# Will this change to a Trainium2 kernel pass its check?

The kernel runs 3 model parts in a row (opt350, modernb, gemma1b) on the 8 cores of one Trainium2 chip. It is written with Tile and Bass and kept as a source tree under src/, which a build step joins into one file. The check builds it, runs it in the instruction-level simulator with the race detector on, and compares the outputs with a reference. The source before the change passes.

## The change

~~~diff
--- /dev/null
+++ b/src/common/colnorm.py
@@ -0,0 +1,36 @@
+from concourse import mybir
+ALU = mybir.AluOpType
+Square = mybir.ActivationFunctionType.Square
+def sum_tiles(cx, bank, src, ready):
+    pe = cx.pe
+    pe.see(*ready)
+    tiles = src.shape[1]
+    for j in range(tiles):
+        last = pe.eng.matmul(bank, lhsT=cx.ones[:], rhs=src[:, j, :], start=j == 0, stop=j == tiles - 1)
+    return pe.tick(last)
+def power(cx, ms, rstd, src, count, eps, ready):
+    dve, pool = cx.dve, cx.pool
+    dve.see(*ready)
+    pool.see(dve.tick(dve.eng.tensor_scalar(ms, src, 1.0 / count, eps, op0=ALU.mult, op1=ALU.add)))
+    return pool.tick(pool.eng.tensor_tensor(rstd, ms, cx.mhalf[:, 0:ms.shape[-1]], ALU.pow))
+def norm_tiles(cx, t, out, v, gain, eps, bank, ready):
+    pe, act, dve = cx.pe, cx.act, cx.dve
+    tiles, n = v.shape[1], v.shape[2]
+    act.see(*ready)
+    rounded = act.tick(act.eng.copy(t.vb[:], v))
+    mark = sum_tiles(cx, bank[:, 0:n], t.vb[:], [rounded])
+    dve.see(rounded)
+    dve.do(dve.eng.tensor_copy(t.c[:], v))
+    dve.see(mark)
+    mean = bank[:, 0:n].unsqueeze(1).to_broadcast([128, tiles, n])
+    c = dve.tick(dve.eng.scalar_tensor_tensor(t.c[:], mean, -1.0 / (128 * tiles), t.c[:], op0=ALU.mult, op1=ALU.add))
+    act.see(c)
+    mark = act.tick(act.eng.activation(t.sqb[:], t.c[:], Square))
+    dve.see(c)
+    dve.tick(dve.eng.tensor_tensor(t.cg[:], t.c[:], gain.unsqueeze(2).to_broadcast([128, tiles, n]), ALU.mult))
+    mark = sum_tiles(cx, bank[:, n:2 * n], t.sqb[:], [mark])
+    rstd = power(cx, t.ms[:, 0:n], t.rstd[:, 0:n], bank[:, n:2 * n], 128 * tiles, eps, [mark])
+    dve.see(rstd, dve.last())
+    wide = t.rstd[:, 0:n].unsqueeze(1).to_broadcast([128, tiles, n])
+    return dve.tick(dve.eng.tensor_tensor(out, t.cg[:], wide, ALU.mult))
+
--- a/src/common/consts.py
+++ b/src/common/consts.py
@@ -11,7 +11,7 @@
     cx.odd = m.place("odd", "const", 1536, [96, 48])
     cx.vrows = m.place("vrows", "const", 1664, [128, 128])
     cx.vcols = m.place("vcols", "const", 1920, [128, 128], F32)
-    cx.mhalf = m.place("mhalf", "const", 7424, [128, 16], F32)
+    cx.mhalf = m.place("mhalf", "const", 9760, [128, 48], F32)
     return [cx.ident, cx.ones, cx.ident32, cx.ones32, cx.odd, cx.vrows, cx.mhalf]
 def diagonal(cx, t, rows, cols, step=1, first=0):
     pool = cx.pool
--- a/src/modernb/enter.py
+++ b/src/modernb/enter.py
@@ -8,7 +8,7 @@
     gain = columns(cx, name).unsqueeze(2).to_broadcast([128, KT, OWN])
     return lane.tick(lane.eng.tensor_tensor(out, bank.rearrange("p (j c) -> p j c", j=KT), gain, ALU.mult))
 def enter(cx, t, y0, ready, duo):
-    dve = cx.dve
+    act, dve = cx.act, cx.dve
     st = Stats(cx.stat, 96, 2, at=16)
     parts = [(y0[:, 0:384], ready[0]), (y0[:, 384:D], ready[1])]
     rstd, _ = row_stats(cx, st, parts, EPS)
@@ -17,5 +17,9 @@
     bank = duo[:, 0:KT * OWN]
     full = turn_rows(cx, bank, lambda j: t.h[:, j * 128:(j + 1) * 128], KT, OWN, cx.odd[:], [mark])
     dve.see(full)
-    return gained(cx, dve, t.hT[:], bank, "modernb_g_a")
+    mark = gained(cx, dve, t.hT[:], bank, "modernb_g_a")
+    full = turn_rows(cx, duo[:, 512:512 + KT * OWN], lambda j: y0[:, j * 128:(j + 1) * 128], KT, OWN, cx.odd[:], [])
+    act.see(full)
+    t.xT_mark = act.tick(act.eng.copy(t.xT[:].rearrange("p j c -> p (j c)"), duo[:, 512:512 + KT * OWN]))
+    return mark
 
--- a/src/modernb/layer.py
+++ b/src/modernb/layer.py
@@ -11,8 +11,9 @@
     m.tables = bands.load_turns(cx, m)
     m.built = bands.build(cx, m, m.edge)
     cx.dve.tick(cx.dve.eng.memset(m.v[:, :, :, 64:65], 1.0))
-def constants(cx, m):
+def constants(cx, m, first):
     with section(cx, "modernb_constants"):
+        first()
         cx.read_pids(cx.act)
         r, duo = cx.ring.take(cx.pe)
         cx.ring.give(r, bands.finish(cx, m, m.edge, m.built, m.tables, duo))
@@ -30,17 +31,17 @@
     with section(cx, "modernb_keys"):
         r, duo = cx.ring.take(cx.pe)
         mark = enter(cx, m, y0, ready, duo)
-        cx.ring.give(r, mark)
+        cx.ring.give(r, mark, m.xT_mark)
         meanwhile()
         qkv.keys_values(cx, m, m.w, [mark], [])
 def queries(cx, m):
     with section(cx, "modernb_queries"):
         m.q_mark = qkv.queries(cx, m, m.w)
-def windows(cx, m, y0, acc):
+def windows(cx, m, acc):
     with section(cx, "modernb_windows"):
         m.pad = cx.pool.tick(cx.pool.eng.memset(m.pT[:, 1152:1216], 0.0))
         m.opened = scores.open_scores(cx, m, [])
-        open_sum(cx, acc, y0, [])
+        open_sum(cx, m, acc, [])
         m.kv_free = [window.cut(cx, cx.dve, m, 0, 6), window.cut(cx, cx.act, m, 6, 6)]
 def attention(cx, m, acc):
     with section(cx, "modernb_attention") as body:
@@ -50,16 +51,16 @@
         aug = scores.shift(cx, m)
         p = close_probs(cx, m, probs, aug)
         mixT = mix(cx, m, [*p, *v, m.pad])
-        marks = add_heads(cx, m, m.w, acc, [mixT])
-        m.heads_free = marks[1]
+        m.heads_free = add_heads(cx, m, m.w, acc, [mixT])
+        m.h2_mark = second_norm(cx, m, acc, m.heads_free)
         body.free([m.heads_free], m.wo)
-        m.h2_mark = second_norm(cx, m, acc, marks)
-def feed(cx, m, acc, meanwhile):
+def feed(cx, m, acc):
     with section(cx, "modernb_mlp") as body:
         hid = mlp.gate_up(cx, m, m.w, [m.h2_mark])
         m.up_free = cx.pe.last()
         body.free([m.up_free], m.wgate, m.wup)
-        meanwhile()
-        y1 = mlp.down(cx, m, m.w, acc, hid)
-        mlp.pick(cx, m, y1)
+        m.y_mark = mlp.down(cx, m, m.w, acc, hid)
+def out(cx, m):
+    with section(cx, "modernb_out"):
+        mlp.turn_out(cx, m, [m.y_mark])
 
--- a/src/modernb/mlp.py
+++ b/src/modernb/mlp.py
@@ -1,6 +1,6 @@
 from concourse import mybir
 from src.modernb.config import HT, KT, OWN
-from src.modernb.project import CUTS, bank
+from src.modernb.project import N
 ALU = mybir.AluOpType
 Gelu = mybir.ActivationFunctionType.Gelu_apprx_tanh
 GROUPS = ((0, 5), (5, 9))
@@ -32,28 +32,27 @@
 def down(cx, t, w, acc, ready):
     pe, act, dve = cx.pe, cx.act, cx.dve
     pe.see(w["wdown"])
-    marks = []
-    for n in (0, 1):
-        for m in range(HT):
-            if n == 0 and m in (0, 5):
-                pe.see(ready[m // 5])
-            last = pe.eng.matmul(bank(acc, n), lhsT=t.hidT[:, m, :], rhs=t.wdown[:, m, CUTS[n]], start=False, stop=m == HT - 1,
-                                 skip_group_check=True)
-        marks.append(pe.tick(last))
-    act.see(marks[0])
-    a = act.tick(act.eng.copy(t.y1[:, CUTS[0]], bank(acc, 0)))
-    dve.see(marks[1])
-    b = dve.tick(dve.eng.tensor_copy(t.y1[:, CUTS[1]], bank(acc, 1)))
-    return [a, b]
-def pick(cx, t, ready):
+    for m in range(HT):
+        if m in (0, 5):
+            pe.see(ready[m // 5])
+        for c in range(KT):
+            last = pe.eng.matmul(acc[:, c * OWN:(c + 1) * OWN], lhsT=t.wdown[:, m, c * 128:(c + 1) * 128],
+                                 rhs=t.hidT[:, m, :], start=False, stop=m == HT - 1 and c == KT - 1, skip_group_check=True)
+    full = pe.tick(last)
+    y = acc[:, 0:N].rearrange("p (j c) -> p j c", j=KT)
+    dve.see(full)
+    picked = dve.tick(dve.eng.tensor_copy(t.y1T[:], y[:, :, 1:32:2]))
+    act.see(picked)
+    return act.tick(act.eng.copy(t.yT[:], y))
+def turn_out(cx, t, ready):
     pe, dve, ring = cx.pe, cx.dve, cx.ring
     pe.see(*ready)
     r, duo = ring.take(pe)
     for j in range(KT):
-        last = pe.eng.matmul(duo[:, j * 16:(j + 1) * 16], lhsT=t.y1[:, j * 128:(j + 1) * 128], rhs=cx.odd[0:OWN, 0:16],
-                             start=j == 0, stop=j == KT - 1)
+        bank = (j >= 3) * 512 + (j % 3) * 128
+        last = pe.eng.matmul(duo[0:OWN, bank:bank + 128], lhsT=t.yT[:, j, :], rhs=cx.ident[:], start=j % 3 == 0, stop=j % 3 == 2)
     dve.see(pe.tick(last))
-    mark = dve.tick(dve.eng.tensor_copy(t.y1T[:].rearrange("p j c -> p (j c)"), duo[:, 0:KT * 16]))
+    src = duo[0:OWN, :].rearrange("p (b c) -> p b c", b=2)[:, :, 0:384]
+    mark = dve.tick(dve.eng.tensor_copy(t.y1[:].rearrange("p (b c) -> p b c", b=2), src))
     ring.give(r, mark)
-    return mark
 
--- a/src/modernb/plan.py
+++ b/src/modernb/plan.py
@@ -39,12 +39,19 @@
     t.shift = m.place("m_shift", "act", 24352, [128, KT, 2])
     t.aug = m.place("m_aug", "act", 24384, [12, 128])
     t.rsum = m.place("m_rsum", "act", 24320, [128, KT], F32)
-    t.h2 = m.place("m_h2", "act", 24640, [OWN, D])
-    t.h2T = m.place("m_h2T", "act", 26176, [128, KT, OWN])
-    t.gelu = m.place("m_gelu", "act", 26752, [128, HT, OWN])
+    t.xT = m.place("m_xT", "act", 26752, [128, KT, OWN])
+    t.c = m.place("m_c", "act", 25216, [128, KT, OWN], F32)
+    t.cg = m.place("m_cg", "act", 3840, [128, KT, OWN], F32)
+    t.vb = m.place("m_vb", "act", 2112, [128, KT, OWN])
+    t.sqb = m.place("m_sqb", "act", 2688, [128, KT, OWN])
+    t.ms = m.place("m_ms", "act", 27328, [128, OWN], F32)
+    t.rstd = m.place("m_rstd", "act", 27520, [128, OWN], F32)
+    t.h2T = m.place("m_h2T", "act", 28576, [128, KT, OWN])
+    t.gelu = m.place("m_gelu", "act", 27712, [128, HT, OWN])
     t.hidT = m.place("m_hidT", "act", 0, [128, HT, OWN])
     t.y1 = m.place("m_y1", "act", 1024, [OWN, D])
     t.y1T = m.place("m_y1T", "act", 2560, [128, KT, 16])
+    t.yT = m.place("m_yT", "act", 29152, [128, KT, OWN])
     return t
 def rows(cx, t, names):
     return {n: (getattr(t, n)[:], cx.ins[f"modernb_w_{n[1:]}"][:, :].rearrange("(j p) n -> p j n", p=128)) for n in names}
--- a/src/modernb/project.py
+++ b/src/modernb/project.py
@@ -1,36 +1,20 @@
-from concourse import mybir
-from src.common.norm import Stats, row_stats, scale_rows
-from src.common.turn import turn_rows
-from src.modernb.config import D, EPS, KT, OWN
-from src.modernb.enter import gained
-CUTS = (slice(0, 384), slice(384, 768))
-def bank(acc, n):
-    return acc[0:OWN, n * 512:n * 512 + 384]
-def open_sum(cx, acc, y0, ready):
+from src.common.colnorm import norm_tiles
+from src.common.consts import columns
+from src.modernb.config import EPS, KT, OWN
+N = KT * OWN
+def open_sum(cx, t, acc, ready):
     pe = cx.pe
     pe.see(*ready)
-    for n in (0, 1):
-        pe.eng.matmul(bank(acc, n), lhsT=cx.odd[:], rhs=y0[:, CUTS[n]], start=True, stop=False)
+    pe.eng.matmul(acc[:, 0:N], lhsT=cx.ident[:], rhs=t.xT[:].rearrange("p j c -> p (j c)"), start=True, stop=False)
 def add_heads(cx, t, w, acc, ready):
     pe = cx.pe
     pe.see(w["wo"], *ready)
-    marks = []
-    for n in (0, 1):
+    for m in range(KT):
         for j in range(KT):
-            last = pe.eng.matmul(bank(acc, n), lhsT=t.mixT[:, j, :], rhs=t.wo[:, j, CUTS[n]], start=False, stop=j == KT - 1)
-        marks.append(pe.tick(last))
-    return marks
-def second_norm(cx, t, acc, marks):
-    act, dve, pe, ring = cx.act, cx.dve, cx.pe, cx.ring
-    st = Stats(cx.stat, OWN, 2, at=32)
-    rstd, off = row_stats(cx, st, list(zip((bank(acc, 0), bank(acc, 1)), marks)), EPS)
-    a = scale_rows(act, cx, t.h2[:, CUTS[0]], bank(acc, 0), st, [off])
-    b = scale_rows(dve, cx, t.h2[:, CUTS[1]], bank(acc, 1), st, [rstd])
-    r, duo = ring.take(pe)
-    out = duo[:, 0:KT * OWN]
-    full = turn_rows(cx, out, lambda j: t.h2[:, j * 128:(j + 1) * 128], KT, OWN, cx.ident[0:OWN, 0:OWN], [a, b])
-    dve.see(full)
-    mark = gained(cx, dve, t.h2T[:], out, "modernb_g_m")
-    ring.give(r, mark)
-    return mark
+            last = pe.eng.matmul(acc[:, m * OWN:(m + 1) * OWN], lhsT=t.wo[:, j, m * 128:(m + 1) * 128], rhs=t.mixT[:, j, :],
+                                 start=False, stop=m == j == KT - 1)
+    return pe.tick(last)
+def second_norm(cx, t, acc, mark):
+    v = acc[:, 0:N].rearrange("p (j c) -> p j c", j=KT)
+    return norm_tiles(cx, t, t.h2T[:], v, columns(cx, "modernb_g_m"), EPS, acc[:, 512:1024], [mark])
 
--- a/src/opt350/layer.py
+++ b/src/opt350/layer.py
@@ -6,15 +6,14 @@
 from src.opt350.config import OWN
 from src.opt350.causal import build_masks
 from src.opt350.ffn import add_partner, down, hidden, own_base
-from src.opt350.project import first_norm, out_projection
+from src.opt350.project import first_norm, open_projection, out_projection
 from src.opt350.second_norm import rest as norm_rest
 from src.opt350.second_norm import second_norm
 def begin(cx, t):
     cx.read_pids(cx.dve)
     t.loaded = cx.stream.run(plan.qkv_loads(cx, t))
     cx.later_vec = load_vectors(cx, cx.sp, LATER_VECTORS)
-    t.w = cx.stream.run(plan.small_loads(cx, t), after=[t.loaded["wk"]])
-    t.w.update(cx.stream.run(plan.later_loads(cx, t)))
+    t.w = cx.stream.run({**plan.small_loads(cx, t), **plan.later_loads(cx, t), **plan.down_loads(cx, t, 0, 2)})
     build_consts(cx)
     t.vec = load_vectors(cx, cx.act, FIRST_VECTORS)
     cx.read_pids(cx.sp)
@@ -26,11 +25,14 @@
 def heads(cx, t):
     warm(cx, 10)
     attention(cx, t)
+def open_project(cx, t):
+    t.open = cx.ring.take(cx.pe)
+    open_projection(cx, t, t.w, t.open[1])
 def project(cx, t):
     with section(cx, "opt350_project"):
-        r, acc = cx.ring.take(cx.pe)
+        r, acc = t.open
         marks = out_projection(cx, t, t.w, acc)
-        t.w.update(cx.stream.run(plan.down_loads(cx, t), after=[t.heads_in]))
+        t.w.update(cx.stream.run(plan.down_loads(cx, t, 2, 4), after=[t.heads_in]))
         warm(cx, 10)
         s, duo = cx.ring.take(cx.pe)
         t.x1 = first_norm(cx, t, acc, marks, duo)
--- a/src/opt350/plan.py
+++ b/src/opt350/plan.py
@@ -64,7 +64,7 @@
     for c in range(4):
         out[f"wup{c}"] = (t.wup[:, :, c * 512:(c + 1) * 512], wup[:, :, c * 512:(c + 1) * 512])
     return out
-def down_loads(cx, t):
+def down_loads(cx, t, lo, hi):
     wdown = cx.ins["opt350_w_down"][:, :].rearrange("(j p) n -> p j n", p=128)
-    return {f"wdown{c}": (t.wdown[:, c * 4:(c + 1) * 4, :], wdown[:, c * 4:(c + 1) * 4, :]) for c in range(4)}
+    return {f"wdown{c}": (t.wdown[:, c * 4:(c + 1) * 4, :], wdown[:, c * 4:(c + 1) * 4, :]) for c in range(lo, hi)}
 
--- a/src/opt350/project.py
+++ b/src/opt350/project.py
@@ -1,7 +1,6 @@
 from src.common.consts import column
 from src.common.norm import Stats, row_stats, scale_rows
 from src.common.turn import affine_out, turn_rows
-from src.common.warm import warm
 from src.opt350.config import EPS, KT, OWN
 def add_row(cx, t, acc, i, ready):
     pe = cx.pe
@@ -9,14 +8,15 @@
     for n in (0, 1):
         cut = slice(n * 512, (n + 1) * 512)
         pe.eng.matmul(acc[0:OWN, cut], lhsT=cx.ones[OWN:OWN + 1, 0:OWN], rhs=t.gm[OWN:OWN + 1, i, cut], start=True, stop=False)
-def out_projection(cx, t, w, acc):
+def open_projection(cx, t, w, acc):
     pe = cx.pe
     add_row(cx, t, acc, 0, [w["rows0"], cx.marks["ones"]])
     pe.see(w["xown"])
     for n in (0, 1):
         cut = slice(n * 512, (n + 1) * 512)
         pe.eng.matmul(acc[0:OWN, cut], lhsT=cx.ident[0:OWN, 0:OWN], rhs=t.xown[:, cut], start=False, stop=False)
-    warm(cx, 7)
+def out_projection(cx, t, w, acc):
+    pe = cx.pe
     pe.see(w["wo"])
     marks = []
     for n in (0, 1):
--- a/src/schedule.py
+++ b/src/schedule.py
@@ -31,7 +31,7 @@
             build_consts32(cx)
             opt.heads(cx, t)
     with exchange.swap(cx, t.x1P[:], t.x1T[:]):
-        modernb.constants(cx, m)
+        modernb.constants(cx, m, lambda: opt.open_project(cx, t))
         opt.project(cx, t)
     with exchange.swap(cx, t.part_in[:], t.part_out[:]):
         modernb.attention_weights(cx, m, t)
@@ -47,13 +47,14 @@
     with exchange.to_zero(cx, [y0_in[:, r, :] for r in range(7)], t.y0[:]):
         modernb.queries(cx, m)
         gemma.turn_first(cx, g, t)
-        modernb.windows(cx, m, t.y0, acc)
+        modernb.windows(cx, m, acc)
     modernb.attention(cx, m, acc)
     gemma.attention_weights(cx, g, m)
     store(cx, outs[0], t.y0[:], y0_in, 96)
     with exchange.gather(cx, g.xg[:], m.y1T[:].rearrange("p j c -> p (j c)"), "R p c -> S p R c"):
-        modernb.feed(cx, m, acc, lambda: None)
+        modernb.feed(cx, m, acc)
     with exchange.to_zero(cx, [y1_in[:, r, :] for r in range(7)], m.y1[:]):
+        modernb.out(cx, m)
         gemma.turn_second(cx, g)
         gemma.tokens(cx, g)
         gemma.mlp_weights(cx, g, m)
~~~

## Review

Nothing has been printed yet apart from the change, which moves m_h2T, m_gelu and mhalf to new offsets, adds eight modernb tiles, drops m_h2 and moves opt350 waits and loads. What do the full placements in src/modernb/plan.py look like, and which tiles lie in the same bytes?

~~~text
$ cat -n src/modernb/plan.py | sed -n '1,75p'
1	from types import SimpleNamespace
2	from src.common.arena import F32
3	from src.modernb.config import D, FF, HALF, HT, KT, OWN, WIN
4	def place(cx):
5	    m = cx.mem
6	    t = SimpleNamespace()
7	    t.wk = m.place("m_wk", "west", 0, [128, KT, D])
8	    t.wv = m.place("m_wv", "west", 9216, [128, KT, D])
9	    t.wq = m.place("m_wq", "west", 18432, [128, KT, D])
10	    t.wo = m.place("m_wo", "west", 27648, [128, KT, D])
11	    t.wdown = m.place("m_wdown", "west", 36864, [128, HT, D])
12	    t.wgate = m.place("m_wgate", "up", 0, [128, KT, FF])
13	    t.wup = m.place("m_wup", "up", 13824, [128, KT, FF])
14	    t.mask = m.place("m_mask", "const", 7488, [128, WIN])
15	    t.maskT = m.place("m_maskT", "const", 7840, [HALF, 2, OWN])
16	    t.sel = m.place("m_sel", "const", 8032, [12, KT, HALF])
17	    t.cosT = m.place("m_cosT", "const", 9088, [128, OWN], F32)
18	    t.sinT = m.place("m_sinT", "const", 9280, [128, OWN], F32)
19	    t.rot = m.place("m_rot", "const", 9472, [128, 128])
20	    t.sign = m.place("m_sign", "const", 9728, [128, 1], F32)
21	    t.kv = m.place("m_kv", "mid", 0, [128, 12, 2 * KT * OWN])
22	    t.h = m.place("m_h", "act", 0, [96, D])
23	    t.hT = m.place("m_hT", "act", 1536, [128, KT, OWN])
24	    t.kb = m.place("m_kb", "act", 2112, [128, KT, OWN])
25	    t.k1 = m.place("m_k1", "act", 2688, [128, KT, OWN], F32)
26	    t.k2 = m.place("m_k2", "act", 3840, [128, KT, OWN], F32)
27	    t.qb = m.place("m_qb", "act", 4992, [128, KT, OWN])
28	    t.q1 = m.place("m_q1", "act", 5568, [128, KT, OWN], F32)
29	    t.q2 = m.place("m_q2", "act", 6720, [128, KT, OWN], F32)
30	    t.mine = m.place("m_mine", "act", 7872, [128, 2 * KT, OWN])
31	    t.qT = m.place("m_qT", "act", 9024, [128, KT, OWN])
32	    t.win = m.place("m_win", "act", 9600, [128, 2 * KT, WIN])
33	    t.turns = m.place("m_turns", "act", 35 * 1024, [OWN, 2, 4, 32])
34	    t.v = m.place("m_v", "act", 31 * 1024, [HALF, 2, 12, 65])
35	    t.pT = m.place("m_pT", "act", 20544, [HALF, 12 * 96 + 64])
36	    t.mix = m.place("m_mix", "act", 22976, [128, KT, 64])
37	    t.mixT = m.place("m_mixT", "act", 23744, [128, KT, OWN])
38	    t.neg = m.place("m_neg", "act", 24320, [128, KT], F32)
39	    t.shift = m.place("m_shift", "act", 24352, [128, KT, 2])
40	    t.aug = m.place("m_aug", "act", 24384, [12, 128])
41	    t.rsum = m.place("m_rsum", "act", 24320, [128, KT], F32)
42	    t.h2 = m.place("m_h2", "act", 24640, [OWN, D])
43	    t.h2T = m.place("m_h2T", "act", 26176, [128, KT, OWN])
44	    t.gelu = m.place("m_gelu", "act", 26752, [128, HT, OWN])
45	    t.hidT = m.place("m_hidT", "act", 0, [128, HT, OWN])
46	    t.y1 = m.place("m_y1", "act", 1024, [OWN, D])
47	    t.y1T = m.place("m_y1T", "act", 2560, [128, KT, 16])
48	    return t
49	def rows(cx, t, names):
50	    return {n: (getattr(t, n)[:], cx.ins[f"modernb_w_{n[1:]}"][:, :].rearrange("(j p) n -> p j n", p=128)) for n in names}
51	def attention_loads(cx, t):
52	    return rows(cx, t, ("wk", "wv", "wq", "wo", "wdown"))
53	def mlp_loads(cx, t):
54	    return rows(cx, t, ("wgate", "wup"))
~~~

The plan lists act tiles up to offset 35 * 1024 and const tiles up to m_sign at 9728; lines 24 to 47 show m_k1, m_k2 and m_kb in bytes that the new vb, sqb and cg take. In which order do the layers of opt350, modernb and gemma1b run, and which exchanges enclose them?

~~~text
$ cat -n src/schedule.py | sed -n '1,67p'
1	from types import SimpleNamespace
2	from src.common import exchange
3	from src.common.arena import F32
4	from src.common.consts import build_consts32, place_consts
5	from src.common.core import Core
6	from src.common.section import section
7	from src.gemma1b import layer as gemma
8	from src.gemma1b import plan as gemma_plan
9	from src.modernb import layer as modernb
10	from src.modernb import plan as modernb_plan
11	from src.opt350 import layer as opt
12	from src.opt350 import plan as opt_plan
13	def store(cx, out, own, slots, rows):
14	    nc = cx.nc
15	    nc.sync.dma_start(out=out[0:rows, :], in_=own)
16	    nc.sync.dma_start(out=out[rows:8 * rows, :].rearrange("(r p) f -> p r f", p=rows), in_=slots[:], cond=cx.sp.pid == 0)
17	def run(tc, ins, outs):
18	    nc = tc.nc
19	    cx = Core(tc, ins, outs)
20	    cx.side = SimpleNamespace(duo=cx.duos[3], credit=[])
21	    cx.stat = cx.mem.place("stat", "const", 7168, [128, 64], F32)
22	    place_consts(cx)
23	    t, m, g = opt_plan.place(cx), modernb_plan.place(cx), gemma_plan.place(cx)
24	    y0_in = cx.mem.place("y0_in", "west", 0, [96, 7, 1024])
25	    y1_in = cx.mem.place("y1_in", "west", 0, [48, 7, 768])
26	    acc = cx.duos[3]
27	    with exchange.alltoall(cx, t.heads, t.mixT):
28	        with section(cx, "opt350_heads"):
29	            opt.begin(cx, t)
30	            modernb.begin(cx, m)
31	            build_consts32(cx)
32	            opt.heads(cx, t)
33	    with exchange.swap(cx, t.x1P[:], t.x1T[:]):
34	        modernb.constants(cx, m)
35	        opt.project(cx, t)
36	    with exchange.swap(cx, t.part_in[:], t.part_out[:]):
37	        modernb.attention_weights(cx, m, t)
38	        modernb.slots(cx, m)
39	        gemma.first_keys(cx, g, t)
40	        opt.up_own(cx, t)
41	        opt.partner(cx, t)
42	        modernb.mlp_weights(cx, m, t)
43	    with exchange.gather(cx, m.kv[:, 2:10, :], m.mine[:].rearrange("p a c -> p (a c)"), "R p c -> S p R c"):
44	        opt.down_own(cx, t)
45	        gemma.projections(cx, g, t)
46	        modernb.keys(cx, m, t.y0, t.y0_marks, lambda: opt.rest(cx, t))
47	    with exchange.to_zero(cx, [y0_in[:, r, :] for r in range(7)], t.y0[:]):
48	        modernb.queries(cx, m)
49	        gemma.turn_first(cx, g, t)
50	        modernb.windows(cx, m, t.y0, acc)
51	    modernb.attention(cx, m, acc)
52	    gemma.attention_weights(cx, g, m)
53	    store(cx, outs[0], t.y0[:], y0_in, 96)
54	    with exchange.gather(cx, g.xg[:], m.y1T[:].rearrange("p j c -> p (j c)"), "R p c -> S p R c"):
55	        modernb.feed(cx, m, acc, lambda: None)
56	    with exchange.to_zero(cx, [y1_in[:, r, :] for r in range(7)], m.y1[:]):
57	        gemma.turn_second(cx, g)
58	        gemma.tokens(cx, g)
59	        gemma.mlp_weights(cx, g, m)
60	    x2 = g.x2[:].rearrange("p j c -> p (j c)")
61	    with exchange.gather(cx, g.x2all[:].rearrange("p r j c -> p r (j c)"), x2, "R p c -> S p R c"):
62	        gemma.attention(cx, g)
63	    store(cx, outs[1], m.y1[:], y1_in, 48)
64	    with exchange.to_zero(cx, [g.parts[:, r, :] for r in range(7)], g.part_out[:]):
65	        gemma.feed(cx, g)
66	    gemma.last(cx, g)
67	    nc.sync.dma_start(out=outs[2][:, :], in_=g.y2[:])
~~~

Schedule lines 33 to 59 put most layer parts inside an exchange (modernb.attention and gemma.attention_weights, lines 51 and 52, stand outside), and line 26 makes acc the fourth duo. How many duos does the ring hold?

~~~text
$ cat -n src/common/core.py | sed -n '1,27p'
1	from src.common.arena import Arena
2	from src.common.lanes import Lane
3	from src.common.rings import DuoRing
4	from src.common.stream import Stream
5	class Core:
6	    def __init__(self, tc, ins, outs):
7	        nc = tc.nc
8	        self.tc, self.nc, self.ins, self.outs = tc, nc, ins, outs
9	        self.pe = Lane(tc, nc.tensor, "pe")
10	        self.act = Lane(tc, nc.scalar, "act")
11	        self.dve = Lane(tc, nc.vector, "dve")
12	        self.pool = Lane(tc, nc.gpsimd, "pool")
13	        self.sp = Lane(tc, nc.sync, "sp")
14	        self.lanes = (self.pe, self.act, self.dve, self.pool, self.sp)
15	        self.fin = tc.alloc_semaphore("fin")
16	        self.mem = Arena(nc)
17	        self.duos = self.mem.duos
18	        self.stream = Stream(tc, self.sp)
19	        self.ring = DuoRing(self.duos[:3])
20	        self.marks = {}
21	        self.vec_sem = [tc.alloc_semaphore("vec_sp"), tc.alloc_semaphore("vec_act")]
22	        self.turn_sem = tc.alloc_semaphore("turn")
23	    def in_order(self):
24	        self.tc.no_sync_barrier()
25	    def read_pids(self, *lanes):
26	        for lane in lanes:
27	            lane.pid = lane.eng.partition_id()
~~~

Core line 19 gives the ring three duos, so open, the constants duo and the next one differ; acc is the fourth. How does the arena place tiles and does it check for overlaps or a size limit?

~~~text
$ cat -n src/common/arena.py | sed -n '1,32p'
1	from concourse import mybir
2	BF = mybir.dt.bfloat16
3	F32 = mybir.dt.float32
4	SIZE = {BF: 2, F32: 4}
5	K = 1024
6	BASE = 16896
7	SPANS = {
8	    "const": (BASE, 10 * K),
9	    "east": (BASE + 10 * K, 30 * K),
10	    "mid": (BASE + 40 * K, 16 * K),
11	    "eastmid": (BASE + 10 * K, 46 * K),
12	    "up": (BASE + 56 * K, 32 * K),
13	    "down": (BASE + 88 * K, 32 * K),
14	    "west": (BASE + 120 * K, 51 * K),
15	    "act": (BASE + 171 * K, 36 * K),
16	}
17	class Arena:
18	    def __init__(self, nc):
19	        self.nc = nc
20	        self.placed = {}
21	        self.duos = [nc.alloc_psum_tensor(f"duo{i}", [128, 1024], F32) for i in range(4)]
22	    def place(self, name, span, at, shape, dtype=BF):
23	        first, room = SPANS[span]
24	        size = SIZE[dtype]
25	        for n in shape[1:]:
26	            size *= n
27	        assert at % 32 == 0 and at + size <= room, (name, at, size, room)
28	        t = self.nc.alloc_sbuf_tensor_at(name, list(shape), dtype, offset=first + at)
29	        self.placed[name] = t
30	        return t
31	    def tensors(self):
32	        return [*self.placed.values(), *self.duos]
~~~

Arena line 27 checks only 32-byte alignment and room. Open hazards: xT read without a mark, acc sharing, mhalf fill. Which sections hold modernb constants, keys, windows, attention and feed, what marks do they pass on, and what else runs in them before open_sum?

~~~text
$ cat -n src/modernb/layer.py | sed -n '1,64p'
1	from src.common.consts import N_FIRST, N_ROWS, turn_vectors
2	from src.common.section import section
3	from src.modernb import bands, mlp, plan, scores, window
4	from src.modernb import qkv as qkv
5	from src.modernb.enter import enter
6	from src.modernb.mix import mix
7	from src.modernb.probs import close_probs, open_probs
8	from src.modernb.project import add_heads, open_sum, second_norm
9	def begin(cx, m):
10	    m.edge = cx.mem.place("m_edge", "act", 30 * 1024, [128, 512])
11	    m.tables = bands.load_turns(cx, m)
12	    m.built = bands.build(cx, m, m.edge)
13	    cx.dve.tick(cx.dve.eng.memset(m.v[:, :, :, 64:65], 1.0))
14	def constants(cx, m):
15	    with section(cx, "modernb_constants"):
16	        cx.read_pids(cx.act)
17	        r, duo = cx.ring.take(cx.pe)
18	        cx.ring.give(r, bands.finish(cx, m, m.edge, m.built, m.tables, duo))
19	        cx.marks["vcols"] = turn_vectors(cx, cx.later_vec, cx.side.duo, N_FIRST, N_ROWS)
20	def slots(cx, m):
21	    with section(cx, "modernb_slots"):
22	        bands.clear_slots(cx, m)
23	def attention_weights(cx, m, t):
24	    with section(cx, "modernb_attention_weights"):
25	        m.w = cx.stream.run(plan.attention_loads(cx, m), after=[t.heads_in])
26	def mlp_weights(cx, m, t):
27	    with section(cx, "modernb_mlp_weights"):
28	        m.w.update(cx.stream.run(plan.mlp_loads(cx, m), after=[t.up_free]))
29	def keys(cx, m, y0, ready, meanwhile):
30	    with section(cx, "modernb_keys"):
31	        r, duo = cx.ring.take(cx.pe)
32	        mark = enter(cx, m, y0, ready, duo)
33	        cx.ring.give(r, mark)
34	        meanwhile()
35	        qkv.keys_values(cx, m, m.w, [mark], [])
36	def queries(cx, m):
37	    with section(cx, "modernb_queries"):
38	        m.q_mark = qkv.queries(cx, m, m.w)
39	def windows(cx, m, y0, acc):
40	    with section(cx, "modernb_windows"):
41	        m.pad = cx.pool.tick(cx.pool.eng.memset(m.pT[:, 1152:1216], 0.0))
42	        m.opened = scores.open_scores(cx, m, [])
43	        open_sum(cx, acc, y0, [])
44	        m.kv_free = [window.cut(cx, cx.dve, m, 0, 6), window.cut(cx, cx.act, m, 6, 6)]
45	def attention(cx, m, acc):
46	    with section(cx, "modernb_attention") as body:
47	        scores.close_scores(cx, m, m.opened, [m.kv_free[0], m.q_mark])
48	        v = window.values(cx, m, [m.kv_free[1]])
49	        probs = open_probs(cx, m, [])
50	        aug = scores.shift(cx, m)
51	        p = close_probs(cx, m, probs, aug)
52	        mixT = mix(cx, m, [*p, *v, m.pad])
53	        marks = add_heads(cx, m, m.w, acc, [mixT])
54	        m.heads_free = marks[1]
55	        body.free([m.heads_free], m.wo)
56	        m.h2_mark = second_norm(cx, m, acc, marks)
57	def feed(cx, m, acc, meanwhile):
58	    with section(cx, "modernb_mlp") as body:
59	        hid = mlp.gate_up(cx, m, m.w, [m.h2_mark])
60	        m.up_free = cx.pe.last()
61	        body.free([m.up_free], m.wgate, m.wup)
62	        meanwhile()
63	        y1 = mlp.down(cx, m, m.w, acc, hid)
64	        mlp.pick(cx, m, y1)
~~~

Keys line 34 runs opt.rest after enter. Which engine fills mhalf, ones and odd, over how many columns, and which marks do the constants carry?

~~~text
$ cat -n src/common/consts.py | sed -n '1,62p'
1	from concourse import mybir
2	from src.common.arena import BF, F32
3	ALU = mybir.AluOpType
4	OUT = -1.0e30
5	def place_consts(cx):
6	    m = cx.mem
7	    cx.ident = m.place("ident", "const", 0, [128, 128])
8	    cx.ones = m.place("ones", "const", 256, [128, 128])
9	    cx.ident32 = m.place("ident32", "const", 512, [128, 128], F32)
10	    cx.ones32 = m.place("ones32", "const", 1024, [128, 128], F32)
11	    cx.odd = m.place("odd", "const", 1536, [96, 48])
12	    cx.vrows = m.place("vrows", "const", 1664, [128, 128])
13	    cx.vcols = m.place("vcols", "const", 1920, [128, 128], F32)
14	    cx.mhalf = m.place("mhalf", "const", 7424, [128, 16], F32)
15	    return [cx.ident, cx.ones, cx.ident32, cx.ones32, cx.odd, cx.vrows, cx.mhalf]
16	def diagonal(cx, t, rows, cols, step=1, first=0):
17	    pool = cx.pool
18	    pool.do(pool.eng.memset(t[:], 0.0))
19	    return pool.tick(pool.eng.affine_select(
20	        t[0:rows, 0:cols], t[0:rows, 0:cols], pattern=[[-step, cols]], compare_op=ALU.not_equal,
21	        fill=1.0, base=-first, channel_multiplier=1))
22	def build_consts(cx):
23	    pool = cx.pool
24	    cx.marks["ident"] = diagonal(cx, cx.ident, 128, 128)
25	    cx.marks["ones"] = pool.tick(pool.eng.memset(cx.ones[:], 1.0))
26	    pool.tick(pool.eng.memset(cx.mhalf[:], -0.5))
27	    cx.marks["odd"] = diagonal(cx, cx.odd, 96, 48, step=2, first=1)
28	def build_consts32(cx):
29	    pool = cx.pool
30	    cx.marks["ident32"] = diagonal(cx, cx.ident32, 128, 128)
31	    cx.marks["ones32"] = pool.tick(pool.eng.memset(cx.ones32[:], 1.0))
32	VECTORS = [
33	    ("opt350_b_q", 0, 1), ("opt350_b_k", 1, 1), ("opt350_b_v", 2, 1),
34	    ("opt350_g_a", 3, 8), ("opt350_b_a", 11, 8), ("opt350_b_up", 19, 16),
35	    ("modernb_g_a", 35, 6), ("modernb_g_m", 41, 6),
36	    ("gemma1b_g_a", 47, 9), ("gemma1b_g_a2", 56, 9), ("gemma1b_g_m", 65, 9), ("gemma1b_g_m2", 74, 9),
37	    ("gemma1b_g_qn", 83, 2), ("gemma1b_g_kn", 85, 2), ("gemma1b_cos", 87, 1), ("gemma1b_sin", 88, 1),
38	]
39	FIRST_VECTORS, LATER_VECTORS = VECTORS[:6], VECTORS[6:]
40	N_FIRST, N_ROWS = 35, 89
41	ROW = {name: (first, n) for name, first, n in VECTORS}
42	def column(cx, name, i=0):
43	    first, n = ROW[name]
44	    assert i < n
45	    return cx.vcols[:, first + i:first + i + 1]
46	def columns(cx, name):
47	    first, n = ROW[name]
48	    return cx.vcols[:, first:first + n]
49	def load_vectors(cx, lane, vectors):
50	    sem = cx.vec_sem[lane is cx.act]
51	    for name, first, n in vectors:
52	        src = cx.ins[name]
53	        flat = src[:, :].flatten() if len(src.shape) == 2 else src[:]
54	        lane.eng.dma_start(out=cx.vrows[first:first + n, :], in_=flat.rearrange("(r f) -> r f", f=128)).then_inc(sem, 16)
55	    return (sem, 16 * len(vectors))
56	def turn_vectors(cx, loaded, duo, first, end):
57	    pe, dve = cx.pe, cx.dve
58	    pe.see(loaded, cx.marks["ident"])
59	    bank = duo[:, 0:64].bitcast(BF)[:, 0:end]
60	    full = pe.tick(pe.eng.transpose(bank, cx.vrows[0:end, :], cx.ident[0:end, 0:end]))
61	    dve.see(full)
62	    return dve.tick(dve.eng.tensor_copy(cx.vcols[:, first:end], bank[:, first:end]))
~~~

Consts line 26 fills all of mhalf on pool, and line 25 ticks ones after ident. Which act mark does PE see in keys_values or queries after xT is written?

~~~text
$ cat -n src/modernb/qkv.py | sed -n '1,45p'
1	from concourse import mybir
2	from src.modernb.config import KT, OWN
3	ALU = mybir.AluOpType
4	N = KT * OWN
5	def project(cx, w, hT, bank, ready):
6	    pe = cx.pe
7	    pe.see(*ready)
8	    for m in range(KT):
9	        for j in range(KT):
10	            last = pe.eng.matmul(bank[:, m * OWN:(m + 1) * OWN], lhsT=w[:, j, m * 128:(m + 1) * 128], rhs=hT[:, j, :],
11	                                 start=j == 0, stop=j == KT - 1)
12	    return pe.tick(last)
13	def turn_by_position(cx, t, out, raw, a, b, bank, rot_bank, full, ready):
14	    pe, act, dve, pool = cx.pe, cx.act, cx.dve, cx.pool
15	    act.see(full)
16	    rounded = act.tick(act.eng.copy(raw[:].rearrange("p j c -> p (j c)"), bank))
17	    pe.see(rounded)
18	    swapped = pe.tick(pe.eng.matmul(rot_bank, lhsT=t.rot[:], rhs=raw[:].rearrange("p j c -> p (j c)"), start=True, stop=True))
19	    wide = lambda table: table[:].unsqueeze(1).to_broadcast([128, KT, OWN])
20	    shape = lambda x: x.rearrange("p (j c) -> p j c", j=KT)
21	    dve.see(rounded, *ready)
22	    dve.tick(dve.eng.tensor_tensor(a[:], shape(bank), wide(t.cosT), ALU.mult))
23	    dve.see(swapped)
24	    both = dve.tick(dve.eng.tensor_tensor(b[:], shape(rot_bank), wide(t.sinT), ALU.mult))
25	    pool.see(both)
26	    return both, pool.tick(pool.eng.tensor_tensor(out, a[:], b[:], ALU.add))
27	def keys_values(cx, t, w, ready, tables):
28	    ring, pe, act = cx.ring, cx.pe, cx.act
29	    r, duo = ring.take(pe)
30	    k = project(cx, t.wk, t.hT, duo[:, 0:N], [w["wk"], *ready])
31	    s, duo2 = ring.take(pe)
32	    v = project(cx, t.wv, t.hT, duo2[:, 0:N], [w["wv"]])
33	    read, turned = turn_by_position(cx, t, t.mine[:, 0:KT, :], t.kb, t.k1, t.k2, duo[:, 0:N], duo[:, 512:512 + N], k, tables)
34	    act.see(v)
35	    copied = act.tick(act.eng.copy(t.mine[:, KT:2 * KT, :], duo2[:, 0:N].rearrange("p (j c) -> p j c", j=KT)))
36	    ring.give(r, read)
37	    ring.give(s, copied)
38	    return [turned, copied]
39	def queries(cx, t, w):
40	    ring, pe = cx.ring, cx.pe
41	    r, duo = ring.take(pe)
42	    q = project(cx, t.wq, t.hT, duo[:, 0:N], [w["wq"]])
43	    read, turned = turn_by_position(cx, t, t.qT[:], t.qb, t.q1, t.q2, duo[:, 0:N], duo[:, 512:512 + N], q, [])
44	    ring.give(r, read)
45	    return turned
~~~

Qkv line 17 makes PE wait for an act mark later than the xT copy, before open_sum runs in windows, so that read is ordered. In opt350, where is heads_in set, and which waits stand before the moved add_row and xown matmuls and after them?

~~~text
$ cat -n src/opt350/project.py | sed -n '1,45p'
1	from src.common.consts import column
2	from src.common.norm import Stats, row_stats, scale_rows
3	from src.common.turn import affine_out, turn_rows
4	from src.common.warm import warm
5	from src.opt350.config import EPS, KT, OWN
6	def add_row(cx, t, acc, i, ready):
7	    pe = cx.pe
8	    pe.see(*ready)
9	    for n in (0, 1):
10	        cut = slice(n * 512, (n + 1) * 512)
11	        pe.eng.matmul(acc[0:OWN, cut], lhsT=cx.ones[OWN:OWN + 1, 0:OWN], rhs=t.gm[OWN:OWN + 1, i, cut], start=True, stop=False)
12	def out_projection(cx, t, w, acc):
13	    pe = cx.pe
14	    add_row(cx, t, acc, 0, [w["rows0"], cx.marks["ones"]])
15	    pe.see(w["xown"])
16	    for n in (0, 1):
17	        cut = slice(n * 512, (n + 1) * 512)
18	        pe.eng.matmul(acc[0:OWN, cut], lhsT=cx.ident[0:OWN, 0:OWN], rhs=t.xown[:, cut], start=False, stop=False)
19	    warm(cx, 7)
20	    pe.see(w["wo"])
21	    marks = []
22	    for n in (0, 1):
23	        cut = slice(n * 512, (n + 1) * 512)
24	        for s in range(KT):
25	            last = pe.eng.matmul(acc[0:OWN, cut], lhsT=t.heads[:, s, :], rhs=t.wo[:, s, cut], start=False, stop=s == KT - 1)
26	            if n == s == 0:
27	                t.heads_in = pe.tick(last)
28	        marks.append(pe.tick(last))
29	    return marks
30	def first_norm(cx, t, acc, marks, duo):
31	    st = Stats(cx.stat, OWN, 2)
32	    halves = [acc[0:OWN, 0:512], acc[0:OWN, 512:1024]]
33	    rstd, off = row_stats(cx, st, list(zip(halves, marks)), EPS)
34	    a = scale_rows(cx.act, cx, t.xn[:, 0:512], halves[0], st, [off])
35	    b = scale_rows(cx.dve, cx, t.xn[:, 512:1024], halves[1], st, [rstd])
36	    out, t.scaled = [], (a, b)
37	    for lane, first, n, at in ((cx.dve, 0, 5, 0), (cx.act, 5, 3, 512)):
38	        bank = duo[:, at:at + n * OWN]
39	        full = turn_rows(cx, bank, lambda j: t.xn[:, (first + j) * 128:(first + j + 1) * 128], n, OWN,
40	                         cx.ident[0:OWN, 0:OWN], [a, b])
41	        lane.see(full)
42	        for j in range(n):
43	            gain, bias = column(cx, "opt350_g_a", first + j), column(cx, "opt350_b_a", first + j)
44	            out.append(affine_out(lane, cx, t.x1T[:, first + j, :], bank[:, j * OWN:(j + 1) * OWN], gain, bias))
45	    return out
~~~

Project lines 12 to 18 show the moved matmuls keep their own waits. Next hazard: add_heads writes parts of one open group with a single stop at the end. Which bank does scores hold open across open_sum?

~~~text
$ cat -n src/modernb/scores.py | sed -n '1,49p'
1	from concourse import mybir
2	from src.common.rings import as_bf16
3	from src.modernb.config import KT, OWN, WIN
4	ALU = mybir.AluOpType
5	X = mybir.AxisListType.X
6	def open_scores(cx, t, ready):
7	    pe, ring = cx.pe, cx.ring
8	    pe.see(*ready)
9	    taken = [ring.take(pe), ring.take(pe)]
10	    banks = [taken[0][1][:, 0:512], taken[0][1][:, 512:1024], taken[1][1][:, 0:512]]
11	    for bank in banks:
12	        for p in (0, 64):
13	            s = slice(p, p + 64)
14	            rhs = t.mask[s, :].unsqueeze(1).to_broadcast([64, 2, WIN])
15	            pe.eng.matmul(bank[s, 0:2 * WIN], lhsT=cx.ident[s, s], rhs=rhs, start=True, stop=False)
16	    return taken, banks
17	def close_scores(cx, t, opened, ready):
18	    pe, dve, ring = cx.pe, cx.dve, cx.ring
19	    taken, banks = opened
20	    pe.see(*ready)
21	    marks = []
22	    for b, bank in enumerate(banks):
23	        for i in (0, 1):
24	            j = 2 * b + i
25	            for p in (0, 64):
26	                last = pe.eng.matmul(bank[p:p + OWN, i * WIN:(i + 1) * WIN], lhsT=t.qT[p:p + 64, j, :],
27	                                     rhs=t.win[p:p + 64, j, :], start=False, stop=i == 1)
28	        marks.append(pe.tick(last))
29	    view = taken[0][1][:, :].rearrange("p (b c) -> p b c", b=2)[:, :, 0:2 * WIN].rearrange("p b (i c) -> p b i c", i=2)
30	    dve.see(marks[1])
31	    a = dve.tick(dve.eng.tensor_reduce(t.neg[:, 0:4].rearrange("p (b i) -> p b i", b=2), view, X, ALU.max, negate=True))
32	    dve.see(marks[2])
33	    view = banks[2][:, 0:2 * WIN].rearrange("p (i c) -> p i c", i=2)
34	    b = dve.tick(dve.eng.tensor_reduce(t.neg[:, 4:6], view, X, ALU.max, negate=True))
35	    ring.give(taken[0][0], a)
36	    ring.give(taken[1][0], b)
37	    return b
38	def shift(cx, t):
39	    pe, dve, act, ring = cx.pe, cx.dve, cx.act, cx.ring
40	    dve.see(dve.last())
41	    dve.do(dve.eng.tensor_copy(t.shift[:, :, 0], t.neg[:]))
42	    low = dve.tick(dve.eng.tensor_tensor(t.shift[:, :, 1], t.neg[:], t.shift[:, :, 0], ALU.subtract))
43	    pe.see(low)
44	    r, duo = ring.take(pe)
45	    bank = as_bf16(duo)[0:12, 0:128]
46	    act.see(pe.tick(pe.eng.transpose(bank, t.shift[:].rearrange("p j two -> p (j two)"), cx.ident[:])))
47	    mark = act.tick(act.eng.copy(t.aug[:], bank))
48	    ring.give(r, mark)
49	    return mark
~~~

Scores lines 15 to 27 show the same partial stops. Where do the warm matmuls write, and could they hit the PSUM group that open_projection now leaves open across the constants section?

~~~text
$ cat -n src/common/warm.py | sed -n '1,8p'
1	def warm(cx, n):
2	    pe = cx.pe
3	    pe.see(cx.marks["ones"])
4	    _, duo = cx.ring.take(pe)
5	    rhs = cx.ones[:].unsqueeze(1).to_broadcast([128, 4, 128])
6	    for i in range(n):
7	        last = pe.eng.matmul(duo[:, 0:512], lhsT=cx.ones[:], rhs=rhs, start=True, stop=True)
8	    return pe.tick(last)
~~~

Warm line 4 also takes a ring turn: before, project's second duo came three turns after its first; now it does again, so they coincide as before and lines 34 to 40 of project.py see both reads first. Which waits of enter stand before the new turn of y0?

~~~text
$ cat -n src/modernb/enter.py | sed -n '1,20p'
1	from concourse import mybir
2	from src.common.consts import columns
3	from src.common.norm import Stats, row_stats
4	from src.common.turn import turn_rows
5	from src.modernb.config import D, EPS, KT, OWN
6	ALU = mybir.AluOpType
7	def gained(cx, lane, out, bank, name):
8	    gain = columns(cx, name).unsqueeze(2).to_broadcast([128, KT, OWN])
9	    return lane.tick(lane.eng.tensor_tensor(out, bank.rearrange("p (j c) -> p j c", j=KT), gain, ALU.mult))
10	def enter(cx, t, y0, ready, duo):
11	    dve = cx.dve
12	    st = Stats(cx.stat, 96, 2, at=16)
13	    parts = [(y0[:, 0:384], ready[0]), (y0[:, 384:D], ready[1])]
14	    rstd, _ = row_stats(cx, st, parts, EPS)
15	    dve.see(rstd)
16	    mark = dve.tick(dve.eng.tensor_scalar(t.h[:], y0[:, 0:D], st.mean, st.rstd, op0=ALU.subtract, op1=ALU.mult))
17	    bank = duo[:, 0:KT * OWN]
18	    full = turn_rows(cx, bank, lambda j: t.h[:, j * 128:(j + 1) * 128], KT, OWN, cx.odd[:], [mark])
19	    dve.see(full)
20	    return gained(cx, dve, t.hT[:], bank, "modernb_g_a")
~~~

Enter lines 13 to 18 answer the question: the statistics take both y0 marks, h follows rstd on DVE, and PE waits for h before its turns, so the added turn of y0 is ordered. What does the check of the changed kernel report?

## Verdict

1. The change keeps the modernb sum transposed in acc, normalizes it by columns, and moves opt350 matmuls and wdown loads earlier.
2. xT: the old open_sum read y0. The act copy now precedes the act mark that PE awaits at qkv.py line 17, before windows.
3. Ring: three duos (core.py line 19), and warm.py line 4 takes one too. Open is turn k, constants k+1, warm k+2, second duo k+3, the same duo as open. The old order also gave k+1 and k+4. Project.py line 40 waits for a and b, which read acc, before overwriting it.
4. Bytes: mhalf at 9760 follows sign at 9728 and ends at 9760 + 192 = 9952, below 10240; pool fills all of it (consts.py line 26). vb, sqb and cg reuse kb, k1 and k2 after close_scores sees q_mark.
5. acc: PE reopens bank 1 for sums while bank 0 keeps the total; no start hits bank 0 before down. Scores.py lines 15 to 27 show the same partial stops.
6. Weighing most: the PSUM group and the tolerance of the bf16 sums. Numeric tolerance, norm.py and gate_up were not read; both likely hold.

Forecast: passes.

## The check

~~~text
tile_stack_opt350_modernb_gemma1b.py: 49 modules, 1951 lines
Relative error of output 0 in the simulator: 3.902e-03
Relative error of output 1 in the simulator: 6.137e-03
Relative error of output 2 in the simulator: 8.890e-03
1 passed
~~~

## What the pass rests on

The check passed with relative errors of 3.902e-03, 6.137e-03 and 8.890e-03, but a pass does not show which wait carries the new norm. Which see calls in the new column norm stand between the PE sum and the DVE read of the mean?

~~~text
$ grep -rnE 'see\(|sum_tiles|mean|start=' src/common/colnorm.py
4:def sum_tiles(cx, bank, src, ready):
6:    pe.see(*ready)
9:        last = pe.eng.matmul(bank, lhsT=cx.ones[:], rhs=src[:, j, :], start=j == 0, stop=j == tiles - 1)
13:    dve.see(*ready)
14:    pool.see(dve.tick(dve.eng.tensor_scalar(ms, src, 1.0 / count, eps, op0=ALU.mult, op1=ALU.add)))
19:    act.see(*ready)
21:    mark = sum_tiles(cx, bank[:, 0:n], t.vb[:], [rounded])
22:    dve.see(rounded)
24:    dve.see(mark)
25:    mean = bank[:, 0:n].unsqueeze(1).to_broadcast([128, tiles, n])
26:    c = dve.tick(dve.eng.scalar_tensor_tensor(t.c[:], mean, -1.0 / (128 * tiles), t.c[:], op0=ALU.mult, op1=ALU.add))
27:    act.see(c)
29:    dve.see(c)
31:    mark = sum_tiles(cx, bank[:, n:2 * n], t.sqb[:], [mark])
33:    dve.see(rstd, dve.last())
~~~

The list shows line 24 as the wait on the PE mark of line 21 between the sum and the DVE read of lines 25 and 26; line 22 awaits the earlier act copy. Does the kernel fail in the race detector once line 24 is gone?

Line 24 of src/common/colnorm.py makes DVE wait for the PE mark of the first sum_tiles (line 21) before line 26 reads that sum from acc bank 1 as the mean. The DVE wait of line 22 covers the act copy that precedes the sum, not the sum. PE and DVE work inside one section with done marks, where Tile adds no wait between the body's own instructions. Without line 24 the DVE read of PSUM is unordered with the six PE matmuls, and the race detector should likely report it on duo3.

~~~diff
--- a/src/common/colnorm.py
+++ b/src/common/colnorm.py
@@ -21,7 +21,6 @@
     mark = sum_tiles(cx, bank[:, 0:n], t.vb[:], [rounded])
     dve.see(rounded)
     dve.do(dve.eng.tensor_copy(t.c[:], v))
-    dve.see(mark)
     mean = bank[:, 0:n].unsqueeze(1).to_broadcast([128, tiles, n])
     c = dve.tick(dve.eng.scalar_tensor_tensor(t.c[:], mean, -1.0 / (128 * tiles), t.c[:], op0=ALU.mult, op1=ALU.add))
     act.see(c)
~~~

Data race: the simulator's race detector likely raises RaceCondition on duo3, between the PE matmul of line 9 and the DVE scalar_tensor_tensor of line 26 in src/common/colnorm.py.

~~~text
tile_stack_opt350_modernb_gemma1b.py: 49 modules, 1950 lines
E   concourse.bass_interp.WorkerRaceCondition: Worker process crashed during simulation: 2 (exit code 1), 3 (exit code 1), 4 (exit code 1), 5 (exit code 1), 6 (exit code 1), 7 (exit code 1), 8 (exit code 1)
E   Worker 2 raised bass_rust.PsumBankConflict: PSUM bank conflict (core 1): DVE READ(duo3) and the earlier PE WRITE(duo3) both use PSUM bank 7, partitions 0-31, and nothing orders them: the earlier instruction is PE instruction #1050 and engine DVE is only synchronized with PE instructions through #1044. Two engines may not access one 2048-byte PSUM bank within the same 32-partition quadrant at the same time, reads included and whether or not their bytes overlap (here partitions 0-127 on PE and 0-127 on DVE): the bank is one single-ported RAM per partition and the hardware does not arbitrate. On trn2 the NEFF runs to completion and NRT reports TRAINIUM_NC_ERROR_TYPE_PSUM_COLLISION (NRT_EXEC_COMPLETED_WITH_ERR, code 1004), a colliding read can return corrupted data and a colliding Activation or DVE write is mostly dropped; measured for every pairing of a PE write, an Activation read or write and a DVE read or write in one block, clean across quadrants and across banks. Order the two with a semaphore wait, or put them on different banks. (neuron-cc's scheduler fences such pairs, in a 
E   Prior Instruction I-2867 :  PE Matmult out=[dt.float32@duo3_set+512:[[1024, 128], [1, 48]]] in=[dt.bfloat16@timed_kernel/m_vb_173_set+240:[[288, 128], [1, 48]], dt.bfloat16@timed_kernel/ones_96_set:[[128, 128], [1, 128]]] start_tensor_calc=False stop_tensor_calc=True tile_size=(128, 128) tile_position=(0, 0)  update:S[pe]++1 layer=timed_kernel
E   Current Instruction I-2871 : DVE TensorScalarPtr wait:S[dve]>=101 out=[dt.float32@timed_kernel/m_c_171_set:[[288, 128], [1, 288]]] in=[dt.float32@duo3_set+512:[[1024, 128], [0, 6], [1, 48]], -0.0013020833333333333, dt.float32@timed_kernel/m_c_171_set:[[288, 128], [1, 288]]] op0=AluOpType.mult reverse0=False op1=AluOpType.add reverse1=False apply_transpose=False is_tensor_scalar_addr=False is_scalar_tensor_tensor=True is_tensor_tensor_scan=False negate_second_output=False  update:S[dve]++1 layer=timed_kernel
E   Prior WRITE AP: PhysicalAccessPattern(ap=[[1024, 128], [1, 48]], offset=512, dtype=dt.float32, dynamic_ap_info=None, memref='duo3', memsetref='duo3_set', shape_register=None, bass_ap=None)
E   Current READ AP: PhysicalAccessPattern(ap=[[1024, 128], [0, 6], [1, 48]], offset=512, dtype=dt.float32, dynamic_ap_info=None, memref='duo3', memsetref='duo3_set', shape_register=None, bass_ap=None)
E   Prior Instruction Traceback:
E     File "test_sim_stack_opt350_modernb_gemma1b.py", line 1161, in test_tile_stack_opt350_modernb_gemma1b
E       _rtest()
E     File "test_sim_stack_opt350_modernb_gemma1b.py", line 867, in test_tile_stack_opt350_modernb_gemma1b
E       _ret = tile_stack_opt350_modernb_gemma1b_kernel(tc, ins, outs)
E     File "src/main.py:8, in tile_stack_opt350_modernb_gemma1b_kernel
E       schedule__run(tc, ins, outs)
E     File "src/schedule.py:51, in schedule__run
E       modernb_layer__attention(cx, m, acc)
E     File "src/modernb/layer.py:55, in modernb_layer__attention
E       m.h2_mark = modernb_project__second_norm(cx, m, acc, m.heads_free)
E     File "src/modernb/project.py:19, in modernb_project__second_norm
E       return common_colnorm__norm_tiles(cx, t, t.h2T[:], v, common_consts__columns(cx, "modernb_g_m"), modernb_config__EPS, acc[:, 512:1024], [mark])
E     File "src/common/colnorm.py:21, in common_colnorm__norm_tiles
E       mark = common_colnorm__sum_tiles(cx, bank[:, 0:n], t.vb[:], [rounded])
E     File "src/common/colnorm.py:9, in common_colnorm__sum_tiles
E       last = pe.eng.matmul(bank, lhsT=cx.ones[:], rhs=src[:, j, :], start=j == 0, stop=j == tiles - 1)
E   Current Instruction Traceback:
E     File "test_sim_stack_opt350_modernb_gemma1b.py", line 1161, in test_tile_stack_opt350_modernb_gemma1b
E       _rtest()
E     File "test_sim_stack_opt350_modernb_gemma1b.py", line 867, in test_tile_stack_opt350_modernb_gemma1b
E       _ret = tile_stack_opt350_modernb_gemma1b_kernel(tc, ins, outs)
E     File "src/main.py:8, in tile_stack_opt350_modernb_gemma1b_kernel
E       schedule__run(tc, ins, outs)
E     File "src/schedule.py:51, in schedule__run
E       modernb_layer__attention(cx, m, acc)
E     File "src/modernb/layer.py:55, in modernb_layer__attention
E       m.h2_mark = modernb_project__second_norm(cx, m, acc, m.heads_free)
E     File "src/modernb/project.py:19, in modernb_project__second_norm
E       return common_colnorm__norm_tiles(cx, t, t.h2T[:], v, common_consts__columns(cx, "modernb_g_m"), modernb_config__EPS, acc[:, 512:1024], [mark])
E     File "src/common/colnorm.py:25, in common_colnorm__norm_tiles
E       c = dve.tick(dve.eng.scalar_tensor_tensor(t.c[:], mean, -1.0 / (128 * tiles), t.c[:], op0=common_colnorm__ALU.mult, op1=common_colnorm__ALU.add))
E   (The other workers' errors are in this exception's `raised`, and on stderr.)
1 failed
~~~

## Why

In src/common/colnorm.py, PE sums m_vb into duo3 at line 9, and DVE reads that sum as the mean at line 26. Between them, dve.see(mark) at line 24 makes DVE wait on semaphore pe. The changed kernel passed with this wait. Without it the run failed with PsumBankConflict on PSUM bank 7: DVE was synchronized with PE only through instruction #1044, and the sum's last write is #1050. The runs do not isolate the ring order, the new tile offsets or the earlier opt350 loads.

To carry away: DVE's read of a PE result held where DVE had waited for the mark ticked after its last matmul, as in down of src/modernb/mlp.py before and after the change, and the read of the mean failed once that wait was gone, though the wait for the act copy stayed.

Read before the verdict: src/modernb/plan.py:1-75, src/schedule.py:1-67, src/common/core.py:1-27, src/common/arena.py:1-32, src/modernb/layer.py:1-64, src/common/consts.py:1-62, src/modernb/qkv.py:1-45, src/opt350/project.py:1-45, src/modernb/scores.py:1-49, src/common/warm.py:1-8, src/modernb/enter.py:1-20.
